# Will this change to a Trainium2 kernel pass its check?

The kernel runs 3 model parts in a row (whispd, granmoe, helium) on the 8 cores of one Trainium2 chip. It is written with Tile and Bass and kept as a source tree under src/, which a build step joins into one file. The check builds it, runs it in the instruction-level simulator with the race detector on, and compares the outputs with a reference. The source before the change passes.

## The change

~~~diff
--- a/src/common/stream.py
+++ b/src/common/stream.py
@@ -5,6 +5,11 @@
     buf: str
     src: object
     part: object = slice(None)
+def halves(buf, src, pieces=2):
+    n = src.shape[2] // pieces
+    for i in range(pieces):
+        cols = slice(i * n, (i + 1) * n)
+        yield Load(buf, src[:, :, cols], (slice(None), slice(None), cols))
 class Gate(NamedTuple):
     mark: str
 class Stream:
--- a/src/granmoe/loads.py
+++ b/src/granmoe/loads.py
@@ -1,4 +1,4 @@
-from src.common.stream import Gate, Load
+from src.common.stream import Gate, Load, halves
 def loads(k, parts):
     names = {"g": "gate", "u": "up", "d": "down"}
     for part in parts.split():
@@ -6,7 +6,7 @@
             yield Gate(part[1:-1])
             continue
         src = k.ins[f"granmoe_w_{names[part[0]]}"][int(part[1]), :, :].rearrange("(k p) f -> p k f", p=128)
-        yield Load("w" + part, src)
+        yield from halves("w" + part, src, 2 if part[0] == "d" else 1)
 def gates(k):
     yield Load("gates", k.ins["granmoe_gates"][:, :])
 
--- a/src/schedule.py
+++ b/src/schedule.py
@@ -15,7 +15,7 @@
     return [*small, *plan.BUFS, *gplan.BUFS, *hplan.BUFS]
 def loads(k):
     yield from wloads.loads(k)
-    yield from gloads.loads(k, "g0 u0 [mix2] d0 g1 u1 d1 [low]")
+    yield from gloads.loads(k, "g0 u0 d0 [mix2] g1 u1 d1 [low]")
     for group in hconfig.VECTORS:
         yield from vectors.loads(k, group)
     yield from gloads.gates(k)
@@ -54,12 +54,13 @@
     def fill():
         bg.step()
         memory.send_keys(k)
-        bg.step(4)
+        bg.step(6)
+        memory.send_values(k)
     out_proj.run(k, "mix1", "rx1", "woA", "woB", "xb1", "x_1", "h2", "h2T", "whispd_g_c", "whispd_b_c", fill)
     k.stage("w_cq")
     cross_attn.queries(k)
     k.stage("w_cross")
-    cross_attn.run(k, {3: bg.step, 5: bg.step, 6: lambda: memory.send_values(k)})
+    cross_attn.run(k, {})
     k.stage("w_mix2")
     all_gather(k, k["rx2"][:], k["mix2"][:], "R p a t -> S p R a t")
     k.stage("w_out2")
--- a/src/whispd/loads.py
+++ b/src/whispd/loads.py
@@ -1,5 +1,5 @@
 from src.common import vectors
-from src.common.stream import Gate, Load
+from src.common.stream import Gate, Load, halves
 from src.whispd.config import COLS, HALF, KT, LOW, VECTORS
 def wide(w):
     return w[:, :].rearrange("(p c) n -> p c n", c=KT)
@@ -35,8 +35,8 @@
     yield Gate("mix1")
     yield row(k, "co", HALF)
     for part, src in zip("AB", heads(w["co"])):
-        yield Load(f"wco{part}", src)
+        yield from halves(f"wco{part}", src)
     yield row(k, "down", HALF)
-    yield Load("wup", wide(w["up"]))
-    yield Load("wdown", wide(w["down"]))
+    yield from halves("wup", wide(w["up"]))
+    yield from halves("wdown", wide(w["down"]))
 
~~~

## Review

The change splits several weight loads into column halves, moves d0 before the mix2 gate, and moves send_values into the out_proj fill. How does src/schedule.py order stages, loads and fill callbacks?

~~~text
$ cat -n src/schedule.py | sed -n '1,80p'
1	from concourse.mybir import EngineType
2	from src.common import consts, ids, stream, vectors
3	from src.common.background import Background
4	from src.common.exchange import all_gather
5	from src.granmoe import config as gconfig, enter as genter, experts, loads as gloads, plan as gplan, result as gresult, select
6	from src.helium import attn, config as hconfig, enter as henter, loads as hloads, out, past, plan as hplan, qkv as hqkv, rope
7	from src.whispd import config as wconfig, cross_attn, enter, ffn, loads as wloads, masks, memory, out_proj, plan, qkv, result, self_attn
8	from src.whispd.config import LOW
9	STAGES = ["w_in", "w_qkv", "w_self", "w_mix1", "w_out1", "w_cq", "w_cross", "w_mix2", "w_out2", "w_up", "w_down", "w_sum",
10	          "g_in", "g_exp", "g_mix", "h_in", "h_qkv", "h_attn", "h_mix", "h_out", "end"]
11	GROUPS = [*wconfig.VECTORS, *hconfig.VECTORS]
12	SHARDS = {**wconfig.SHARDS, **gconfig.SHARDS, **hconfig.SHARDS}
13	def bufs():
14	    small = [*consts.bufs("w_in", "end"), *ids.bufs("w_in", "end"), *vectors.bufs(GROUPS, "w_in", "h_in")]
15	    return [*small, *plan.BUFS, *gplan.BUFS, *hplan.BUFS]
16	def loads(k):
17	    yield from wloads.loads(k)
18	    yield from gloads.loads(k, "g0 u0 [mix2] d0 g1 u1 d1 [low]")
19	    for group in hconfig.VECTORS:
20	        yield from vectors.loads(k, group)
21	    yield from gloads.gates(k)
22	    yield from hloads.trig(k)
23	    yield from gloads.loads(k, "g2 u2 d2 g3 u3 d3")
24	    yield from hloads.loads(k)
25	def setup(k):
26	    k.vec = vectors.Vectors(k, GROUPS)
27	    k.stream = stream.Stream(k, loads(k))
28	    k.stage("w_in")
29	    consts.make(k)
30	    ids.load(k)
31	    masks.run(k)
32	    k.vec.widen(wconfig.VECTORS[0])
33	def late_setup(k):
34	    for v in ("v1", "cv0"):
35	        qkv.set_ones(k, k[v])
36	    for m in ("mix1", "mix2"):
37	        k.nc.gpsimd.memset(k[m][64:128, 1, :], 0.0)
38	    select.run(k)
39	def whispd(k):
40	    bg = Background(memory.units(k))
41	    enter.run(k)
42	    late_setup(k)
43	    k.stage("w_qkv")
44	    k.vec.widen(wconfig.VECTORS[1], 4)
45	    memory.twice(k)
46	    qkv.run(k)
47	    k.stage("w_self")
48	    self_attn.run(k, bg)
49	    k.stage("w_mix1")
50	    all_gather(k, k["rx1"][:], k["mix1"][:], "R p a t -> S p R a t")
51	    bg.step(6)
52	    k.vec.widen(wconfig.VECTORS[2])
53	    k.stage("w_out1")
54	    def fill():
55	        bg.step()
56	        memory.send_keys(k)
57	        bg.step(4)
58	    out_proj.run(k, "mix1", "rx1", "woA", "woB", "xb1", "x_1", "h2", "h2T", "whispd_g_c", "whispd_b_c", fill)
59	    k.stage("w_cq")
60	    cross_attn.queries(k)
61	    k.stage("w_cross")
62	    cross_attn.run(k, {3: bg.step, 5: bg.step, 6: lambda: memory.send_values(k)})
63	    k.stage("w_mix2")
64	    all_gather(k, k["rx2"][:], k["mix2"][:], "R p a t -> S p R a t")
65	    k.stage("w_out2")
66	    out_proj.run(k, "mix2", "rx2", "wcoA", "wcoB", "xb2", "x_2", "h3", "h3T", "whispd_g_m", "whispd_b_m", lambda: None)
67	    k.stage("w_up")
68	    ffn.up(k)
69	    k.stage("w_down")
70	    ffn.down(k)
71	    k.stage("w_sum")
72	    all_gather(k, k["rx3"][:], k["part"][:LOW, :], "R p d -> S p R d")
73	    all_gather(k, k["rx3b"][:], k["part"][LOW:, :], "R p d -> S p R d")
74	def granmoe(k):
75	    k.stage("g_in")
76	    result.low(k, 0)
77	    k.stream.advance()
78	    k.vec.widen(hconfig.VECTORS[0], 2)
79	    genter.run(k)
80	    k.stage("g_exp")
~~~

The lines showed d0 at line 18 behind the mix2 gate, fill at lines 54 to 57, and cross_attn.run at line 62 with three callbacks that the change removes. How does Stream in src/common/stream.py issue Load entries, free gates and decide that a buffer may be filled?

~~~text
$ cat -n src/common/stream.py | sed -n '1,80p'
1	from typing import NamedTuple
2	from src.common import order
3	RING = 24
4	class Load(NamedTuple):
5	    buf: str
6	    src: object
7	    part: object = slice(None)
8	class Gate(NamedTuple):
9	    mark: str
10	class Stream:
11	    def __init__(self, k, loads):
12	        self.k, self.loads, self.next, self.count = k, list(loads), 0, 0
13	        self.held = None
14	        self.sems = [k.tc.alloc_semaphore(f"load{i}") for i in range(RING)]
15	    def advance(self):
16	        k = self.k
17	        while self.next < len(self.loads):
18	            one = self.loads[self.next]
19	            if isinstance(one, Gate):
20	                if one.mark not in k.marks:
21	                    return
22	                self.held = k.marks[one.mark]
23	                self.next += 1
24	                continue
25	            if not k.arena.open(one.buf):
26	                return
27	            first = self.next
28	            while self.next < len(self.loads) and getattr(self.loads[self.next], "buf", None) == one.buf:
29	                self.next += 1
30	            self.issue(self.loads[first:self.next])
31	    def issue(self, parts):
32	        k, sem = self.k, self.sems[self.count % RING]
33	        self.count += 1
34	        tile = k[parts[0].buf]
35	        with k.tc.tile_critical(name=f"load_{parts[0].buf}", done={(sem, 16 * len(parts)): [tile[:]]}) as section:
36	            for one in parts:
37	                k.nc.sync.dma_start(out=tile[one.part], in_=one.src).then_inc(sem, 16)
38	        if self.held is not None:
39	            order.after(k, section, self.held, "loads wait for the exchange")
40	            self.held = None
~~~

The schedule showed that memory.units feeds the Background and that send_keys and send_values are called from fill and cross_attn.run. What does src/whispd/memory.py do in units, send_keys and send_values?

~~~text
$ cat -n src/whispd/memory.py | sed -n '1,80p'
1	from src.common import transpose
2	from src.common.dt import ACT, BF16, F32
3	from src.common.exchange import to_pair
4	from src.common.gemm import chain
5	from src.whispd.config import COLS, KT
6	from src.whispd.qkv import make_values, split_values
7	TILES = 6
8	RING = (4, 5, 6, 7)
9	def turn(k, i, bank):
10	    t = k.banks.tile(bank, (128, KT, 128), BF16, "memT_ps")
11	    transpose.blocks(k, t, k[f"mem{i // 3}"][:, i % 3, :], range(KT), 128)
12	    out = k["memT"][:, :, i * 128:(i + 1) * 128]
13	    (k.nc.scalar.copy if i < 4 else k.nc.vector.tensor_copy)(out, t[:])
14	def keys(k, n, part, bank):
15	    cols = slice(n * 384, (n + 1) * 384)
16	    ps = k.banks.tile(bank, (128, 384), F32, "ck_ps")
17	    if part == 0:
18	        chain(k, ps[:], ((k["wck"][:, c, 0:128], k["memT"][:, c, cols]) for c in range(KT)))
19	        k.nc.scalar.activation(k["ckA0"][:, cols], ps[:], ACT.Identity, bias=k.vec.col("whispd_b_ck"))
20	    else:
21	        chain(k, ps[:], ((k["wck2"][:, c, :], k["memT"][:, c, cols]) for c in range(KT)))
22	        k.nc.scalar.activation(k["ckB0"][:, cols], ps[:], ACT.Identity, bias=k["bck2"][:])
23	def twice(k):
24	    for j in range(2):
25	        k.nc.gpsimd.tensor_copy(k["wck2"][:, :, 64 * j:64 * j + 64], k["wck"][:, :, 128:COLS])
26	    k.nc.gpsimd.tensor_copy(k["bck2"][0:64, :], k.vec.col("whispd_b_ck", 1, 64))
27	    k.nc.gpsimd.tensor_copy(k["bck2"][64:128, :], k.vec.col("whispd_b_ck", 1, 64))
28	def values(k, i, bank):
29	    ps = k.banks.tile(bank, (128, COLS), F32, "cv_ps")
30	    make_values(k, ps[:], [k["memT"][:, c, i * 128:(i + 1) * 128] for c in range(KT)], k["wcv"], k["bcv_row"])
31	    split_values(k.nc.scalar.copy, k["cv0"][:, i, :], ps)
32	def units(k):
33	    ring = 0
34	    for n in range(2):
35	        for i in range(3 * n, 3 * n + 3):
36	            turn(k, i, RING[ring % 4])
37	            ring += 1
38	            yield
39	        for part in range(2):
40	            keys(k, n, part, RING[ring % 4])
41	            ring += 1
42	            yield
43	    for i in range(TILES):
44	        values(k, i, RING[ring % 4])
45	        ring += 1
46	        yield
47	def send_keys(k):
48	    to_pair(k, "keys", [(k[f"ck{n}1"][:], k[f"ck{n}0"][:], e) for n, e in (("A", 0x00FF), ("B", 0xFF00))])
49	def send_values(k):
50	    parts = ((slice(0, 3), 0x00FF), (slice(3, 6), 0xFF00))
51	    to_pair(k, "values", [(k["cv1"][:, s, :], k["cv0"][:, s, :], e) for s, e in parts])
~~~

The schedule showed plan.BUFS as part of the buffer list. Which stage lifetimes does src/whispd/plan.py give to the weight buffers and the gather buffers?

~~~text
$ cat -n src/whispd/plan.py | sed -n '1,80p'
1	from src.common.arena import Buf
2	from src.common.dt import BF16, F32
3	from src.whispd.config import COLS, D, HALF, KT, LOW, S
4	BUFS = [
5	    Buf("x2", (HALF, 2, D), BF16, "w_in", "w_in"),
6	    Buf("h1", (HALF, 2, D), BF16, "w_in", "w_in"),
7	    Buf("h1T", (128, KT, 2 * HALF), BF16, "w_in", "w_qkv"),
8	    *[Buf(n, (128, KT, COLS), BF16, "w_in", "w_qkv") for n in ("wq", "wk", "wv")],
9	    Buf("bv_row", (1, COLS), BF16, "w_in", "w_qkv"),
10	    Buf("qA", (128, HALF), BF16, "w_qkv", "w_self"),
11	    Buf("qB", (64, HALF), BF16, "w_qkv", "w_self"),
12	    Buf("kA", (128, 2 * HALF), BF16, "w_qkv", "w_self"),
13	    Buf("kB", (64, 2 * HALF), BF16, "w_qkv", "w_self"),
14	    Buf("v1", (HALF, 2, 320), BF16, "w_in", "w_self"),
15	    *[Buf(n, (HALF, 2, HALF), BF16, "w_in", "w_self") for n in ("mask", "maskT")],
16	    Buf("diag1", (HALF, 3, HALF), BF16, "w_self", "w_self"),
17	    Buf("pT1", (HALF, 6, HALF), BF16, "w_self", "w_self"),
18	    Buf("mix1", (128, 2, HALF), BF16, "w_in", "w_mix1"),
19	    Buf("rx1", (128, 8, 2, HALF), BF16, "w_in", "w_out1"),
20	    Buf("woA", (128, 4, D), BF16, "w_in", "w_out1"),
21	    Buf("woB", (64, 4, D), BF16, "w_in", "w_out1"),
22	    *[Buf(n, (HALF, D), BF16, "w_in", "w_up") for n in ("bo_row", "bco_row", "bdown_row")],
23	    Buf("xb1", (HALF, D), F32, "w_in", "w_out1"),
24	    Buf("x_1", (HALF, D), F32, "w_out1", "w_cq"),
25	    Buf("h2", (HALF, D), BF16, "w_out1", "w_out1"),
26	    Buf("h2T", (128, KT, HALF), BF16, "w_out1", "w_cq"),
27	    *[Buf(n, (128, KT, COLS), BF16, "w_in", {"wcq": "w_cq", "wck": "w_out1", "wcv": "w_cross"}[n]) for n in ("wcq", "wck", "wcv")],
28	    Buf("bcv_row", (1, COLS), BF16, "w_in", "w_cross"),
29	    *[Buf(f"mem{i}", (128, 3, D), BF16, "w_in", "w_mix1") for i in range(2)],
30	    Buf("memT", (128, KT, S // 2), BF16, "w_in", "w_cross"),
31	    Buf("wck2", (128, KT, 128), BF16, "w_in", "w_out1"),
32	    Buf("bck2", (128, 1), F32, "w_in", "w_out1"),
33	    *[Buf(f"{n}{i}", (128, S // 2), BF16, "w_in", "w_cross") for n in ("ckA", "ckB") for i in range(2)],
34	    *[Buf(f"cv{i}", (128, 6, 320), BF16, "w_in", "w_cross") for i in range(2)],
35	    Buf("cqA", (128, HALF), BF16, "w_cq", "w_cross"),
36	    Buf("cqB", (64, HALF), BF16, "w_cq", "w_cross"),
37	    Buf("diag2", (HALF, 3, HALF), BF16, "w_cross", "w_cross"),
38	    Buf("pT2", (128, 3, 12, HALF), BF16, "w_cross", "w_cross"),
39	    Buf("mix2", (128, 2, HALF), BF16, "w_in", "w_mix2"),
40	    Buf("rx2", (128, 8, 2, HALF), BF16, "w_in", "w_out2"),
41	    Buf("wcoA", (128, 4, D), BF16, "w_in", "w_out2"),
42	    Buf("wcoB", (64, 4, D), BF16, "w_in", "w_out2"),
43	    Buf("xb2", (HALF, D), F32, "w_cq", "w_out2"),
44	    Buf("x_2", (HALF, D), F32, "w_out2", "w_up"),
45	    Buf("h3", (HALF, D), BF16, "w_out2", "w_out2"),
46	    Buf("h3T", (128, KT, HALF), BF16, "w_out2", "w_up"),
47	    Buf("xb3", (HALF, D), F32, "w_up", "w_down"),
48	    Buf("wup", (128, KT, D), BF16, "w_in", "w_up"),
49	    Buf("wdown", (128, KT, D), BF16, "w_in", "w_down"),
50	    Buf("hidT", (128, KT, HALF), BF16, "w_up", "w_down"),
51	    Buf("part", (HALF, D), BF16, "w_in", "w_sum"),
52	    Buf("y0Tb", (128, KT, 64), BF16, "g_mix", "g_mix"),
53	    Buf("y0", (128, D), BF16, "g_mix", "g_mix"),
54	    Buf("y0b", (64, D), BF16, "g_mix", "g_mix"),
55	    Buf("rx3", (LOW, 8, D), BF16, "w_in", "g_in"),
56	    Buf("rx3b", (HALF - LOW, 8, D), BF16, "w_in", "g_mix"),
57	]
~~~

The lines showed that advance in src/common/stream.py joins consecutive Load entries of one buffer into one issue with 16 increments per part, that memory.units yields per turn, key part and value tile, and that send_values reads all of cv0. How does src/common/exchange.py implement to_pair and all_gather?

~~~text
$ cat -n src/common/exchange.py | sed -n '1,80p'
1	from concourse import bass, mybir
2	from concourse.replica_groups import get_hbm_peer
3	from src.common.dt import GROUP
4	def broadcast(k, dst, src, **pattern):
5	    with k.tc.collective(replica_groups=GROUP, shared_outs=[dst], sems=1) as cc:
6	        inc = cc.remote_dma_broadcast_einops(dst, src, remote_sem=cc.sems[0], **pattern)
7	        cc.wait_inc(cc.sems[0], inc, acquire=[dst])
8	def all_gather(k, dst, src, pattern):
9	    broadcast(k, dst, src, repeat=pattern)
10	def all_to_all(k, dst, src, pattern):
11	    broadcast(k, dst, src, rearrange=pattern)
12	def to_pair(k, stream, sends):
13	    dsts = [dst for dst, _, _ in sends]
14	    with k.tc.collective(replica_groups=GROUP, shared_outs=dsts, sems=1, stream=stream) as cc:
15	        sem = cc.sems[0]
16	        for arm in k.tc.SwitchCoreId([mybir.EngineType.Pool], n=128):
17	            peer = get_hbm_peer(arm.pa)
18	            cc.remote_dma_fused([
19	                bass.RemoteDMATransfer(
20	                    dma_engine_mask=engines & peer.peer_dma_mask,
21	                    srcs=[src],
22	                    dsts=[bass.Dst(dst, rid=peer.peer_routing_id, pnc=peer.peer_pid, write_sem=sem.sem)],
23	                )
24	                for dst, src, engines in sends
25	            ])
26	        cc.wait_inc(sem, sum(e.bit_count() for _, _, e in sends), acquire=dsts)
~~~

The plan showed buffers with a first and a last stage, such as wcv and cv0 living to w_cross, but no offsets. How does src/common/arena.py place buffers, and what does open mean?

~~~text
$ cat -n src/common/arena.py | sed -n '1,80p'
1	from typing import NamedTuple
2	from src.common.dt import nbytes
3	LIMIT = 200 * 1024
4	STEP = 64
5	class Buf(NamedTuple):
6	    name: str
7	    shape: tuple
8	    dtype: object
9	    first: str
10	    last: str
11	def lay_out(bufs, stages):
12	    at = {s: i for i, s in enumerate(stages)}
13	    span = {b.name: (at[b.first], at[b.last], -(-nbytes(b.shape, b.dtype) // STEP) * STEP) for b in bufs}
14	    assert len(span) == len(bufs), "two buffers of one name"
15	    placed, offsets = [], {}
16	    for b in sorted(bufs, key=lambda b: (span[b.name][0] - span[b.name][1], -span[b.name][2])):
17	        first, last, size = span[b.name]
18	        assert first <= last, b
19	        busy = sorted((o, o + n) for o, n, f, l in placed if f <= last and first <= l)
20	        o = 0
21	        for lo, hi in busy:
22	            if o + size <= lo:
23	                break
24	            o = max(o, hi)
25	        placed.append((o, size, first, last))
26	        offsets[b.name] = o
27	    top = max(o + n for o, n, _, _ in placed)
28	    assert top <= LIMIT, f"SBUF plan takes {top} of {LIMIT} bytes"
29	    return offsets, top
30	class Arena:
31	    def __init__(self, pool, bufs, stages):
32	        self.pool, self.bufs, self.tiles = pool, {b.name: b for b in bufs}, {}
33	        self.at = {s: i for i, s in enumerate(stages)}
34	        self.now = 0
35	        self.offsets, self.top = lay_out(bufs, stages)
36	    def open(self, name):
37	        return self.at[self.bufs[name].first] <= self.now
38	    def __getitem__(self, name):
39	        b = self.bufs[name]
40	        assert self.at[b.first] <= self.now <= self.at[b.last], f"{name} is used outside its stages ({b.first} to {b.last})"
41	        if name not in self.tiles:
42	            self.tiles[name] = self.pool.tile(list(b.shape), b.dtype, name=name, offset=self.offsets[name])
43	        return self.tiles[name]
~~~

The schedule showed out_proj.run receiving fill as its last argument. At which point does src/whispd/out_proj.py call it, and which PSUM banks and buffers are in use there?

~~~text
$ cat -n src/whispd/out_proj.py | sed -n '1,70p'
1	from concourse import bass
2	from src.common import norms
3	from src.common.dt import ALU, F32
4	from src.common.gemm import chain
5	from src.whispd.config import D, GROUPS, HALF, LN_EPS
6	from src.whispd.enter import turn
7	def run(k, mark, rx, wA, wB, residual, x, h, hT, gain, bias, fill):
8	    mine = k[rx][:].rearrange("p (g h) a t -> p h g a t", h=2)[:, bass.ds(k.ids.pe % 2, 1), :, :, :]
9	    mine = mine.rearrange("p o g a t -> p (o g) a t")
10	    stats = k.small.tile([HALF, 2, 6], F32, name=f"st_{x}")
11	    mv = k.small.tile([HALF, 2], F32, name=f"mv_{x}")
12	    rstd = k.small.tile([HALF, 1], F32, name=f"rs_{x}")
13	    for n in range(2):
14	        cols = slice(n * 384, (n + 1) * 384)
15	        ps = k.banks.tile(n, (HALF, 384), F32, "o_ps")
16	        pairs = [(mine[:, g, 0, :], k[wA][:, g, cols]) for g in range(GROUPS)]
17	        pairs += [(mine[0:64, g, 1, :], k[wB][:, g, cols]) for g in range(GROUPS)]
18	        first = chain(k, ps[:], pairs)
19	        k.marks.setdefault(mark, first)
20	        k.nc.vector.tensor_tensor(k[x][:, cols], ps[:], k[residual][:, cols], ALU.add)
21	        norms.row_stats(k, k[x][:, cols], 1, stats, n)
22	    fill()
23	    norms.center(k, k[h][:], k[x][:], stats[:], mv[:], rstd[:], LN_EPS)
24	    turn(k, k[h], k[hT], gain, bias, (2, 3), HALF)
~~~

The schedule showed cross_attn.run receiving a dictionary keyed 3, 5 and 6, which the change empties. How does src/whispd/cross_attn.py use that dictionary, and when does it read cv1 and cv0?

~~~text
$ cat -n src/whispd/cross_attn.py | sed -n '1,80p'
1	from src.common import softmax
2	from src.common.dt import ALU, F32
3	from src.whispd.config import COLS, HALF, S, SCALE
4	from src.whispd.qkv import AUG, project
5	from src.whispd.self_attn import head, mix_out
6	def queries(k):
7	    k.nc.gpsimd.tensor_tensor(k["xb2"][:], k["x_1"][:], k["bco_row"][:], ALU.add)
8	    for j, (name, cols, rows) in enumerate((("cqA", slice(0, 128), 128), ("cqB", slice(128, COLS), 64))):
9	        ps = k.banks.tile(j, (rows, HALF), F32, "cq_ps")
10	        project(k, ps[:], k["wcq"], cols, k["h2T"], slice(0, HALF))
11	        k.nc.vector.tensor_scalar(k[name][:], ps[:], k.vec.col("whispd_b_cq", j, rows), None, ALU.add)
12	def keys(k, h, i, n):
13	    j, at = divmod(i, S // 2)
14	    return (k[f"ckB{j}"][0:64, :] if h == 2 else k[f"ckA{j}"][64 * h:64 * h + 64, :])[:, at:at + n]
15	class Heads:
16	    def __init__(self, k):
17	        self.k, self.scored = k, 0
18	        self.part = k.small.tile([HALF, 12], F32, name="max2_part")
19	        self.mx = k.small.tile([HALF, 3], F32, name="max2")
20	        self.pv = k.banks.tile(7, (128, 3, HALF), F32, "pv2_ps")
21	    def scores(self, h, n):
22	        k = self.k
23	        s = k.banks.tile(self.scored % 4, (HALF, 384), F32, "s2_ps")
24	        k.nc.tensor.matmul(s[:], head(k, "cqA", "cqB", h), keys(k, h, n * 384, 384), start=True, stop=True)
25	        softmax.row_max(k, self.part[:, self.scored:self.scored + 1], s[:])
26	        self.scored += 1
27	        if n == 3:
28	            softmax.row_max(k, self.mx[:, h:h + 1], self.part[:, 4 * h:4 * h + 4])
29	            softmax.neg_diag(k, k["diag2"][:, h, :], self.mx[:, h:h + 1], HALF)
30	    def weights(self, h, n):
31	        k = self.k
32	        st = k.banks.tile(4 + n, (128, 4, HALF), F32, "st2_ps")
33	        softmax.shift(k, st[:], k["diag2"][:, h:h + 1, :].to_broadcast([HALF, 4, HALF]), 128, start=True)
34	        for i in range(4):
35	            k.nc.tensor.matmul(st[:, i, :], keys(k, h, (4 * n + i) * 128, 128), head(k, "cqA", "cqB", h), start=False, stop=i == 3)
36	        softmax.exp(k, k["pT2"][:, h, 4 * n:4 * n + 4, :], st[:], SCALE)
37	    def mix(self, h, n):
38	        k = self.k
39	        for i in range(4 * n, 4 * n + 4):
40	            v = k[f"cv{i // 6}"][:, i % 6, AUG[h]:AUG[h] + 128]
41	            k.nc.tensor.matmul(self.pv[:, h, :], v, k["pT2"][:, h, i, :], start=i == 0, stop=i == 11)
42	ORDER = "s00 s01 s02 s03 s10 s11 s12 w00 w01 w02 s13 s20 m00 s21 m01 s22 m02 w10 w11 w12 s23 m10 m11 m12 w20 w21 w22 m20 m21 m22"
43	def run(k, between):
44	    heads = Heads(k)
45	    steps = {"s": heads.scores, "w": heads.weights, "m": heads.mix}
46	    for i, step in enumerate(ORDER.split()):
47	        steps[step[0]](int(step[1]), int(step[2]))
48	        between.get(i, lambda: None)()
49	    inverse = k.small.tile([128, 2, HALF], F32, name="inv2")
50	    mix_out(k, k["mix2"], heads.pv, inverse)
~~~

The lines showed to_pair issuing on Pool with a named stream, fill running before norms.center in out_proj, and cv1 read by mix in cross_attn. The schedule showed self_attn.run receiving bg at line 48. How many units run there, and which banks does it use?

~~~text
$ cat -n src/whispd/self_attn.py | sed -n '1,60p'
1	from src.common import softmax
2	from src.common.dt import F32
3	from src.whispd.config import HALF, SCALE
4	from src.whispd.qkv import AUG
5	def head(k, a, b, h):
6	    return k[b][:, :] if h == 2 else k[a][64 * h:64 * h + 64, :]
7	def mix_out(k, out, ps, inverse):
8	    softmax.divide(k, out[0:64, 0, :], ps[0:64, 0, :], ps[64:128, 0, :], inverse[0:64, 0, :])
9	    softmax.divide(k, out[64:128, 0, :], ps[64:128, 1, :], ps[0:64, 1, :], inverse[64:128, 0, :])
10	    softmax.divide(k, out[0:64, 1, :], ps[0:64, 2, :], ps[64:128, 2, :], inverse[0:64, 1, :])
11	def scores(k, h, mx):
12	    ps = k.banks.tile(h, (HALF, 2 * HALF), F32, "s1_ps")
13	    k.nc.tensor.matmul(ps[:], k["ident"][:HALF, :HALF], k["mask"][:].rearrange("p i t -> p (i t)"), start=True, stop=False)
14	    k.nc.tensor.matmul(ps[:], head(k, "qA", "qB", h), head(k, "kA", "kB", h), start=False, stop=True)
15	    softmax.row_max(k, mx[:, h:h + 1], ps[:])
16	    softmax.neg_diag(k, k["diag1"][:, h, :], mx[:, h:h + 1], HALF)
17	def weights(k, h):
18	    st = k.banks.tile(h, (HALF, 2, HALF), F32, "st1_ps")
19	    k.nc.tensor.matmul(st[:], k["ident"][:HALF, :HALF], k["maskT"][:], start=True, stop=False)
20	    softmax.shift(k, st[:], k["diag1"][:, h:h + 1, :].to_broadcast([HALF, 2, HALF]), HALF, start=False)
21	    for i in range(2):
22	        k.nc.tensor.matmul(st[:, i, :], head(k, "kA", "kB", h)[:, i * HALF:(i + 1) * HALF], head(k, "qA", "qB", h), start=False, stop=i == 1)
23	    softmax.exp(k, k["pT1"][:, 2 * h:2 * h + 2, :], st[:], SCALE)
24	def mix(k, pv, h):
25	    for i in range(2):
26	        k.nc.tensor.matmul(pv[:, h, :], k["v1"][:, i, AUG[h]:AUG[h] + 128], k["pT1"][:, 2 * h + i, :], start=i == 0, stop=i == 1)
27	def run(k, bg):
28	    mx = k.small.tile([HALF, 3], F32, name="max1")
29	    inverse = k.small.tile([128, 2, HALF], F32, name="inv1")
30	    for h in range(3):
31	        scores(k, h, mx)
32	    bg.step(2)
33	    weights(k, 0)
34	    weights(k, 1)
35	    bg.step()
36	    weights(k, 2)
37	    pv = k.banks.tile(3, (128, 3, HALF), F32, "pv1_ps")
38	    mix(k, pv, 0)
39	    mix(k, pv, 1)
40	    mix(k, pv, 2)
41	    mix_out(k, k["mix1"], pv, inverse)
~~~

The stream handed whole or sliced tiles to a critical section with a done map. Which buffers, with their stages, does the granmoe plan declare for wd0 and its neighbours?

~~~text
$ grep -rnE 'Buf\(' src/granmoe/plan.py
6:    *[Buf(f"wg{e}", (128, DT, F), BF16, FROM[e], "g_exp") for e in range(4)],
7:    *[Buf(f"wu{e}", (128, DT, F), BF16, FROM[e], "g_exp") for e in range(4)],
8:    *[Buf(f"wd{e}", (128, FT, D), BF16, FROM[e], "g_exp") for e in range(4)],
9:    Buf("gates", (T, 4), BF16, "w_in", "g_in"),
10:    Buf("xT", (128, UNIQUE, T), BF16, "g_in", "h_in"),
11:    Buf("xgT", (128, DT, T), BF16, "g_in", "g_exp"),
12:    Buf("sqT", (128, UNIQUE, T), BF16, "g_in", "g_in"),
13:    Buf("rstd_g", (T, 1), F32, "g_in", "g_exp"),
14:    Buf("weight", (T, 4), F32, "g_in", "g_exp"),
15:    *[Buf(f"{n}{i}", (T, F), BF16, "g_exp", "g_exp") for n in ("sg", "hid") for i in range(2)],
16:    *[Buf(f"ehT{i}", (128, FT, T), BF16, "g_exp", "g_exp") for i in range(2)],
17:    Buf("yb", (T, D), BF16, "g_exp", "g_mix"),
18:    Buf("y5", (128, DT, 24), BF16, "g_mix", "g_mix"),
19:    Buf("rx5", (128, 8, DT * 24), BF16, "g_exp", "h_in"),
20:    Buf("rx6", (128, D), BF16, "g_exp", "h_mix"),
21:    Buf("sel16", (T, ROWS), BF16, "w_in", "g_mix"),
22:    Buf("sum16", (128, ROWS), BF16, "w_in", "h_mix"),
23:    Buf("x16", (ROWS, 768), BF16, "g_mix", "h_mix"),
24:    Buf("y16", (ROWS, D), BF16, "g_mix", "h_mix"),
25:    Buf("rx7", (T, D), BF16, "g_exp", "end"),
~~~

The granmoe plan showed wd0 beginning at stage FROM[0], like wg0 and wu0. Which stages does FROM name, and hence can wd0 open before the mix2 mark?

~~~text
$ cat -n src/granmoe/plan.py | sed -n '1,6p'
1	from src.common.arena import Buf
2	from src.common.dt import BF16, F32
3	from src.granmoe.config import D, DT, F, FT, ROWS, T, UNIQUE
4	FROM = ("w_in", "w_mix1", "w_mix1", "w_mix2")
5	BUFS = [
6	    *[Buf(f"wg{e}", (128, DT, F), BF16, FROM[e], "g_exp") for e in range(4)],
~~~

FROM[0] is w_in, so wd0 opens early. Counting yields: self_attn takes units 0 to 2, mix1 takes 3 to 8, fill takes 9 then 10 to 15 after the change, ending with RING bank 7, which pv2_ps also names. The lines of src/whispd/memory.py showed the value units calling make_values and split_values, but not these helpers. Which parts of cv0 do split_values and make_values write, and is all of it written before send_values?

~~~text
$ cat -n src/whispd/qkv.py | sed -n '1,60p'
1	from concourse import bass
2	from src.common.dt import ALU, F32
3	from src.common.gemm import chain
4	from src.whispd.config import COLS, HALF, KT
5	AUG = (0, 64, 192)
6	def set_ones(k, v):
7	    k.nc.gpsimd.memset(v[:, :, 64:128], 1.0)
8	    k.nc.gpsimd.memset(v[:, :, 256:320], 1.0)
9	def make_values(k, ps, hT_tiles, w, bias):
10	    n = ps.shape[0]
11	    k.nc.tensor.matmul(ps, k["ones"][0:1, :n], bias[0:1, :], start=True, stop=False)
12	    chain(k, ps, ((hT, w[:, c, :]) for c, hT in enumerate(hT_tiles)), first=False)
13	def split_values(copy, out, ps):
14	    copy(out[:, 0:64], ps[:, 0:64])
15	    copy(out[:, 128:256], ps[:, 64:192])
16	def project(k, ps, w, cols, hT, tokens):
17	    chain(k, ps, ((w[:, c, cols], hT[:, c, tokens]) for c in range(KT)))
18	def run(k):
19	    nc, hT = k.nc, k["h1T"]
20	    own, both = bass.ds(k.ids.pe % 2 * HALF, HALF), slice(0, 2 * HALF)
21	    a = k.banks.tile(0, (128, 3 * HALF), F32, "qkA_ps")
22	    b = k.banks.tile(1, (64, 3 * HALF), F32, "qkB_ps")
23	    for ps, cols, part, rows in ((a, slice(0, 128), "A", 128), (b, slice(128, COLS), "B", 64)):
24	        i = 0 if part == "A" else 1
25	        project(k, ps[:, :HALF], k["wq"], cols, hT, own)
26	        project(k, ps[:, HALF:], k["wk"], cols, hT, both)
27	        nc.vector.tensor_scalar(k["q" + part][:], ps[:, :HALF], k.vec.col("whispd_b_q", i, rows), None, ALU.add)
28	        nc.vector.tensor_scalar(k["k" + part][:], ps[:, HALF:], k.vec.col("whispd_b_k", i, rows), None, ALU.add)
29	    v = k.banks.tile(2, (HALF, 2, COLS), F32, "v_ps")
30	    for i in range(2):
31	        make_values(k, v[:, i, :], [hT[:, c, i * HALF:(i + 1) * HALF] for c in range(KT)], k["wv"], k["bv_row"])
32	    for i in range(2):
33	        split_values(k.nc.scalar.copy, k["v1"][:, i, :], v[:, i, :])
~~~

The last lines showed split_values with set_ones covering cv0 columns 0 to 320. Open: how the race detector compares interleaved halves, and remote queue capacity. The question now is whether the changed kernel passes.

## Verdict

1. The change loads wco, wup, wdown and wd as two column halves, loads d0 before the mix2 gate, and runs the six value units and send_values inside fill.
2. Semaphore counts: stream.py lines 28 to 37 join both halves into one issue, done at 16 times 2 increments. The issue order and ring index stay.
3. Memory: FROM[0] is w_in (granmoe/plan.py line 4), so wd0 opens at stage 0. arena.py lines 17 to 25 keep overlapping lifetimes apart, so wd0 has no earlier owner. The mix2 dependency moves to the g1 load.
4. Units: self_attn takes 3, mix1 6, fill 1, which completes the keys. The next 6 complete cv0; set_ones and split_values cover its 320 columns. cv0, cv1, memT, wcv live to w_cross.
5. PSUM: the units use banks 4 to 7; out_proj uses 0 to 3. cv_ps in bank 7 now precedes pv2_ps.
6. Exchange: keys, values and mix2 keep their traced order. Values has its own stream; wait_inc acquires cv1 before mix reads it.
7. Risk that weighs most: the two unordered DMAs write interleaved but disjoint columns. The detector's overlap test was not read, so this stays open, as does remote queue capacity. Both likely come out clean.

Forecast: passes.

## The check

~~~text
tile_stack_whispd_granmoe_helium.py: 45 modules, 1212 lines
Relative error of output 0 in the simulator: 4.671e-03
Relative error of output 1 in the simulator: 4.875e-03
Relative error of output 2 in the simulator: 5.755e-03
1 passed
~~~

## What the pass rests on

The check printed 1 passed with three relative errors below 6e-03, so the forecast of a pass held. The detector and queue questions stay unexplained by a pass alone. This patch asks whether tracing the six value units before send_values inside fill is what keeps the send's source written.

The changed fill in src/schedule.py runs the six remaining units and then send_values. That traced order makes cv0 written before to_pair reads its slices 0 to 3 and 3 to 6. With the two lines exchanged, the send is traced first, so Tile likely lets it wait for set_ones alone, and the later split_values copies become writes after that read. Columns 0 to 64 and 128 to 256 of cv0 are then unwritten when the remote send reads them, so the run should fail as a bad read.

~~~diff
--- a/src/schedule.py
+++ b/src/schedule.py
@@ -54,8 +54,8 @@
     def fill():
         bg.step()
         memory.send_keys(k)
+        memory.send_values(k)
         bg.step(6)
-        memory.send_values(k)
     out_proj.run(k, "mix1", "rx1", "woA", "woB", "xb1", "x_1", "h2", "h2T", "whispd_g_c", "whispd_b_c", fill)
     k.stage("w_cq")
     cross_attn.queries(k)
~~~

Bad read: the build should pass, and the simulator likely stops at the remote send in src/common/exchange.py because cv0 holds uninitialized bytes in columns 0 to 64 and 128 to 256.

~~~text
tile_stack_whispd_granmoe_helium.py: 45 modules, 1212 lines
E   concourse.bass_interp.WorkerFailure: Worker process crashed during simulation: 1 (exit code 1), 4 (exit code 1), 7 (exit code 1), 8 (exit code 1)
E   Worker 1 raised RuntimeError: Attempt to read data for sbuf tensor cv0_281 (id: 42) accessed memory that's partially uninitialized [len(self.mem_ids) = 174]
E   caused by RuntimeError: in instruction I-694: OpDebugInfo(OpDebugInfoData { op_name: None, tensorizer_id: None, filename: Some("tile_stack_whispd_granmoe_helium.py"), lineno: Some(135), bass_funcname: Some("common_exchange__to_pair"), kernel_name: Some("test_tile_stack_whispd_granmoe_helium:timed_kernel"), 
E   (The other workers' errors are in this exception's `raised`, and on stderr.)
1 failed
~~~

## Why

In src/schedule.py the changed fill traces bg.step(6) before memory.send_values, so the six value units of src/whispd/memory.py, whose split_values copies fill the columns of cv0 that set_ones leaves, come before to_pair reads cv0 as its source. The changed kernel passed; with just those two lines exchanged, worker 1 raised an error for a read of partially uninitialized cv0, in an instruction from to_pair. That run bears out that the pass rests on the traced order of units and send. The runs do not isolate the column halves, whose two DMAs raise one load semaphore by 32 in src/common/stream.py, nor the move of d0 ahead of the mix2 gate. In these runs, the kernel held where all six value units were traced before the send of cv0, and failed where they were traced after it.

Read before the verdict: src/schedule.py:1-80, src/common/stream.py:1-80, src/whispd/memory.py:1-80, src/whispd/plan.py:1-80, src/common/exchange.py:1-80, src/common/arena.py:1-80, src/whispd/out_proj.py:1-70, src/whispd/cross_attn.py:1-80, src/whispd/self_attn.py:1-60, src/granmoe/plan.py:1-6, src/whispd/qkv.py:1-60.
